# Will this change to a Trainium2 kernel pass its check?

The kernel runs 3 model parts in a row (retnet, t5enc, opt) on the 8 cores of one Trainium2 chip. It is written with Tile and Bass and kept as a source tree under src/, which a build step joins into one file. The check builds it, runs it in the instruction-level simulator with the race detector on, and compares the outputs with a reference. The source before the change passes.

## The change

~~~diff
--- a/src/common/gather.py
+++ b/src/common/gather.py
@@ -5,5 +5,6 @@
     out, slot = flat.rearrange("p (r f) -> p r f", r=CORES), env.exchange.slot()
     count = env.exchange.gather(out, mine.rearrange("p k t -> p (k t)"), slot)
     env.exchange.arrived(slot, count, out)
+    env.stream.yield_to(env.hidden[chunk.home])
     return Gathered(flat.rearrange("p (r k t) -> p r k t", r=CORES, k=KT), chunk)
 
--- a/src/common/loom.py
+++ b/src/common/loom.py
@@ -26,6 +26,9 @@
         for stage in stages:
             for us in stage:
                 self.step(us)
+    def some(self, stage, steps):
+        for _ in range(steps):
+            self.step(next(stage))
     def braid(self, *shares):
         live = [[0.0, total, stage] for stage, total in shares]
         while live:
--- a/src/common/stream.py
+++ b/src/common/stream.py
@@ -27,6 +27,7 @@
 class Stream:
     def __init__(self, env, loads):
         self.env, self.waiting, self.live, self.head, self.count = env, list(loads), [], 0, 0
+        self.behind = None
         self.lanes = [env.tc.alloc_semaphore(f"weights{i}") for i in range(LANES)]
     def room(self, need):
         if not self.live:
@@ -46,10 +47,17 @@
             self.issue(load)
             self.live.append(load)
     def issue(self, load):
-        lane = self.lanes[self.count % LANES]
+        nc, lane, tiles = self.env.nc, self.lanes[self.count % LANES], [load.tile]
         self.count += 1
-        with self.env.tc.tile_critical(name="weights", done={(lane, DONE): [load.tile]}):
-            self.env.nc.sync.dma_start(out=load.tile, in_=load.view()).then_inc(lane, DONE)
+        if self.behind is not None:
+            tiles.append(self.behind)
+        with self.env.tc.tile_critical(name="weights", done={(lane, DONE): tiles}):
+            if self.behind is not None:
+                nc.sync.keepalive_nop([nc.sync.lower_ap(self.behind)])
+            nc.sync.dma_start(out=load.tile, in_=load.view()).then_inc(lane, DONE)
+        self.behind = None
+    def yield_to(self, tile):
+        self.behind = tile
     def free(self, load):
         load.freed = True
         while self.live and self.live[0].freed:
--- a/src/common/vectors.py
+++ b/src/common/vectors.py
@@ -1,8 +1,8 @@
 from src.common.kinds import BF16, F32, P
 GROUPS = (
     ("retnet_g_a", 1, 16), ("retnet_g_m", 1, 16), ("t5enc_g_a", 1, 16), ("t5enc_g_m", 1, 16),
-    ("opt_g_a", 2, 16), ("opt_b_a", 2, 16),
-    ("opt_g_m", 2, 16), ("opt_b_m", 2, 16), ("opt_b_o", 2, 16), ("opt_b_down", 2, 16),
+    (None, 4, 16),
+    ("opt_g_a", 2, 16), ("opt_b_a", 2, 16), ("opt_g_m", 2, 16), ("opt_b_m", 2, 16), ("opt_b_o", 2, 16), ("opt_b_down", 2, 16),
     ("opt_b_up", 2, 8), ("opt_b_q", 2, 2), ("opt_b_k", 2, 2), ("opt_b_v", 2, 2),
 )
 class Vectors:
@@ -19,7 +19,7 @@
         nc.vector.memset(rows_in, 0.0)
         for name, layers, rows in GROUPS:
             first = self.where[name][0] - b * P
-            if 0 <= first < P:
+            if name and 0 <= first < P:
                 src = env.ins[name]
                 src = src.rearrange("l (m p) -> (l m) p", p=P) if layers > 1 else src.rearrange("(m p) -> m p", p=P)
                 nc.scalar.dma_start(out=rows_in[first : first + layers * rows, :], in_=src)
@@ -28,6 +28,10 @@
         turned = self.env.arena.bank(self.bank, [P, P], BF16)
         self.env.nc.tensor.transpose(turned, rows_in, self.env.const.identity)
         self.env.nc.vector.tensor_copy(self.cols[:, b * P : (b + 1) * P], turned)
+    def later(self, b):
+        rows_in = self.load(b)
+        yield 12.0
+        self.turn(b, rows_in)
     def get(self, name, layer=0):
         first, rows = self.where[name]
         return self.cols[:, first + layer * rows : first + (layer + 1) * rows]
--- a/src/retnet/ingest.py
+++ b/src/retnet/ingest.py
@@ -40,6 +40,7 @@
     for j in range(chunk.tiles):
         src = env.ins["retnet_x"][chunk.tile_cols(j), :].rearrange("(r t) f -> r t f", r=CORES)
         nc.gpsimd.dma_start(out=rows[j * GRAIN : (j + 1) * GRAIN, :], in_=src[bass.ds(pid, 1), :, :].rearrange("r t f -> (r t) f"))
+    yield 8.0
     turned = arena.bank(bank, [P, KT, chunk.own], BF16)
     for k in range(KT):
         nc.tensor.transpose(turned[:, k, :], rows[:, k * P : (k + 1) * P], env.const.identity[: chunk.own, : chunk.own])
--- a/src/retnet/layer.py
+++ b/src/retnet/layer.py
@@ -5,29 +5,28 @@
 from src.common.project_out import partial_sums
 from src.common.residual import streams
 from src.common.settle import to_hidden, to_layer
-from src.retnet import ingest, mlp, project, tables
+from src.retnet import ingest, mlp, project
 from src.retnet.config import CHUNKS, EPS
 from src.retnet.plan import VT, Buffers, Weights
 from src.retnet.retention import Retention
+from src.retnet.tables import Tables
 NORM_BANK, STAT_BANK, OUT_BANK = 7, 6, 6
 class Retnet:
     def __init__(self, env, weights):
         self.env, self.w, self.bufs = env, weights, Buffers(env)
         self.evac, self.x = Evac(env.nc), streams(env, CHUNKS)
-        self.turn = Banks(env.arena, (4, 5, 6))
+        self.turn, self.tables = Banks(env.arena, (4, 5, 6)), Tables(env, self.bufs)
         self.hidden, self.attention = [None, None], [None, None]
         self.first, self.second = [None, None], [None, None]
     def gain(self, name):
         return self.env.vectors.get(name)
-    def tables(self):
-        tables.rotation(self.env, self.bufs, self.turn)
-        tables.decay(self.env, self.bufs)
+    def own_stream(self):
+        for c in CHUNKS:
+            yield from ingest.own_rows(self.env, c, self.x[c.index], 7)
     def load_rows(self, c):
         return ingest.load_rows(self.env, c)
     def ingest(self, c, rows):
         self.hidden[c.index] = yield from ingest.normed(self.env, c, rows, self.gain("retnet_g_a"), self.turn, self.evac)
-    def own_rows(self, c):
-        return ingest.own_rows(self.env, c, self.x[c.index], 7)
     def project(self, c, part):
         h, banks, last = self.hidden[c.index], self.env.banks, c is CHUNKS[-1]
         if part in ("q", "k"):
--- a/src/retnet/tables.py
+++ b/src/retnet/tables.py
@@ -1,25 +1,30 @@
 from src.common.kinds import ACT, ALU, BF16, F32, I32, P
 from src.retnet.config import KEY_SCALE, TOKENS
-def rotation(env, bufs, banks):
-    nc = env.nc
-    for i, (name, out) in enumerate((("retnet_cos", bufs.cos), ("retnet_sin", bufs.sin))):
-        rows = env.arena.sbuf("att", [P, TOKENS // P, P], BF16, bufs.temp + i * 1536)
-        nc.scalar.dma_start(out=rows, in_=env.ins[name].rearrange("(n p) c -> p n c", p=P))
-        turned = banks.take([P, TOKENS], BF16)
-        for n in range(TOKENS // P):
-            nc.tensor.transpose(turned[:, n * P : (n + 1) * P], rows[:, n, :], env.const.identity)
-        nc.vector.tensor_copy(out, turned)
-def decay(env, bufs):
-    nc = env.nc
-    gap = env.arena.sbuf("att", [P, TOKENS], I32, bufs.temp)
-    nc.gpsimd.iota(gap, pattern=[[1, TOKENS]], base=0, channel_multiplier=-1)
-    wide = env.arena.sbuf("att", [P, TOKENS], F32, bufs.temp + 4 * TOKENS)
-    nc.vector.tensor_scalar(wide, gap, 0, None, op0=ALU.max)
-    rate = env.arena.sbuf("att", [P, 1], BF16, bufs.temp + 8 * TOKENS)
-    nc.scalar.dma_start(out=rate, in_=env.ins["retnet_log_decay"][:].partition_broadcast(P))
-    rate32 = env.arena.sbuf("att", [P, 1], F32, bufs.temp + 8 * TOKENS + 32)
-    nc.vector.tensor_copy(rate32, rate)
-    nc.scalar.activation(wide, wide, ACT.Exp, scale=rate32)
-    nc.vector.tensor_scalar(wide, wide, KEY_SCALE, None, op0=ALU.mult)
-    nc.gpsimd.affine_select(bufs.fade, wide, pattern=[[1, TOKENS]], compare_op=ALU.is_ge, fill=0.0, base=0, channel_multiplier=-1)
+class Tables:
+    def __init__(self, env, bufs):
+        self.env, self.bufs = env, bufs
+        tile = lambda shape, dtype, at: env.arena.sbuf("att", shape, dtype, bufs.temp + at)
+        self.rows = [tile([P, TOKENS // P, P], BF16, i * 1536) for i in range(2)]
+        self.gap, self.wide = tile([P, TOKENS], I32, 3072), tile([P, TOKENS], F32, 3072 + 4 * TOKENS)
+        self.rate, self.rate32 = tile([P, 1], BF16, 9216), tile([P, 1], F32, 9248)
+    def load(self):
+        nc, ins = self.env.nc, self.env.ins
+        for rows, name in zip(self.rows, ("retnet_cos", "retnet_sin")):
+            nc.scalar.dma_start(out=rows, in_=ins[name].rearrange("(n p) c -> p n c", p=P))
+        nc.scalar.dma_start(out=self.rate, in_=ins["retnet_log_decay"][:].partition_broadcast(P))
+        nc.gpsimd.iota(self.gap, pattern=[[1, TOKENS]], base=0, channel_multiplier=-1)
+    def rotation(self, banks):
+        nc = self.env.nc
+        for rows, out in zip(self.rows, (self.bufs.cos, self.bufs.sin)):
+            turned = banks.take([P, TOKENS], BF16)
+            for n in range(TOKENS // P):
+                nc.tensor.transpose(turned[:, n * P : (n + 1) * P], rows[:, n, :], self.env.const.identity)
+            nc.vector.tensor_copy(out, turned)
+    def decay(self):
+        nc, wide = self.env.nc, self.wide
+        nc.vector.tensor_scalar(wide, self.gap, 0, None, op0=ALU.max)
+        nc.vector.tensor_copy(self.rate32, self.rate)
+        nc.scalar.activation(wide, wide, ACT.Exp, scale=self.rate32)
+        nc.vector.tensor_scalar(wide, wide, KEY_SCALE, None, op0=ALU.mult)
+        nc.gpsimd.affine_select(self.bufs.fade, wide, pattern=[[1, TOKENS]], compare_op=ALU.is_ge, fill=0.0, base=0, channel_multiplier=-1)
 
--- a/src/schedule.py
+++ b/src/schedule.py
@@ -39,36 +39,35 @@
     ret = Retnet(env, weights[0])
     env.stream = Stream(env, [x for w in weights for x in w.loads])
     rows = [ret.load_rows(a)]
+    gains = vectors.load(0)
+    ret.tables.load()
     env.stream.pump(1)
     rows.append(ret.load_rows(b))
     env.stream.pump()
-    first = vectors.load(0)
-    vectors.turn(0, first)
+    vectors.turn(0, gains)
     loom.run(ret.ingest(a, rows[0]))
-    ret.tables()
+    ret.tables.rotation(ret.turn)
     loom.braid((ret.project(a, "q"), 6.3), (ret.ingest(b, rows[1]), 3.2))
-    loom.run(ret.project(a, "k"), ret.project(a, "v"), ret.project(a, "gate"))
     env.pid = env.nc.gpsimd.partition_id()
-    for c in LONG:
-        ret.own_rows(c)
-    for i in (1, 2):
-        vectors.turn(i, vectors.load(i))
-    loom.run(ret.scores(a), ret.project(b, "q"), ret.mix(a))
+    loom.spawn(ret.own_stream())
+    loom.run(ret.project(a, "k"))
+    ret.tables.decay()
+    loom.run(ret.project(a, "v"), ret.project(a, "gate"), ret.scores(a), ret.project(b, "q"), ret.mix(a))
     norm = loom.spawn(ret.head_norm(a))
-    loom.run(ret.project(b, "k"))
+    loom.run(ret.project(b, "k"), ret.project(b, "v"))
     loom.join(norm)
     loom.run(ret.project_out(a))
     to_a = loom.spawn(ret.settle(a))
-    loom.run(ret.project(b, "v"), ret.project(b, "gate"), ret.scores(b))
+    for i in (1, 2):
+        loom.spawn(vectors.later(i))
+    loom.run(ret.project(b, "gate"), ret.scores(b), ret.mix(b))
+    norm = loom.spawn(ret.head_norm(b))
     up = ret.up(a, loom.join(to_a))
-    loom.step(next(up))
-    loom.run(ret.mix(b))
-    norm = loom.spawn(ret.head_norm(b))
-    loom.run(up)
+    loom.some(up, 3)
     loom.join(norm)
     loom.run(ret.project_out(b))
     to_b = loom.spawn(ret.settle(b))
-    loom.run(ret.down(a))
+    loom.run(up, ret.down(a))
     done_a = loom.spawn(ret.finish(a))
     loom.run(ret.up(b, loom.join(to_b)), ret.down(b))
     done_b = loom.spawn(ret.finish(b))
@@ -85,28 +84,50 @@
     for part in "kv":
         loom.run(t5.project(b, hid, part, env.banks))
     loom.braid((t5.attend(a), 20), (t5.project(b, hid, "q", side), 6.3))
-    loom.run(t5.project_out(a, side))
+    attend = t5.attend(b)
+    out = t5.project_out(a, side)
+    for _ in range(8):
+        loom.some(out, 2)
+        loom.some(attend, 1)
     to_a = loom.spawn(t5.settle(a))
-    loom.run(t5.attend(b), t5.project_out(b, side))
+    loom.run(out, attend, t5.project_out(b, side))
     to_b = loom.spawn(t5.settle(b))
     loom.run(t5.gated(a, loom.join(to_a), env.banks), t5.down(a, env.banks))
     done_a = loom.spawn(t5.finish(a))
-    loom.run(t5.gated(b, loom.join(to_b), env.banks), t5.down(b, env.banks))
-    done_b = loom.spawn(t5.finish(b))
-    hidden = loom.join(done_a)
+    loom.run(t5.gated(b, loom.join(to_b), env.banks))
+    opt_layers(env, weights[1:], t5, done_a)
+def opt_layers(env, weights, t5, done):
+    loom = env.loom
+    a, b = SHORT
+    hidden = loom.join(done)
     bufs = opt_plan.Buffers(env)
-    for i in range(2):
-        hidden = opt_layer(env, Opt(env, i, weights[1 + i], t5.opt_x, bufs), hidden)
+    filler = t5.down(LONG[1], env.banks)
+    first, second = (Opt(env, i, weights[i], t5.opt_x, bufs) for i in range(2))
+    for part in "kvq":
+        loom.run(first.project(a, hidden[0], part))
+    loom.braid((first.attend(a), 8), (all_parts(first, b, hidden[1]), 6.3))
+    loom.run(first.project_out(a))
+    to_a = loom.spawn(first.settle(a))
+    loom.braid((first.attend(b), 4), (take(filler, 5), 5))
+    loom.run(first.project_out(b))
+    to_b = loom.spawn(first.settle(b))
+    loom.run(filler)
+    loom.spawn(t5.finish(LONG[1]))
+    hidden = mlp(loom, first, (to_a, to_b))
+    tasks = []
+    for c in SHORT:
+        loom.run(all_parts(second, c, loom.join(hidden[c.index])), second.attend(c), second.project_out(c))
+        tasks.append(loom.spawn(second.settle(c)))
+    mlp(loom, second, tasks)
     while loom.tasks:
         loom.join(loom.tasks[0])
-def opt_layer(env, opt, hidden):
-    loom, tasks = env.loom, []
-    for c in SHORT:
-        h = hidden[c.index] if not hasattr(hidden[c.index], "gen") else loom.join(hidden[c.index])
-        for part in "kvq":
-            loom.run(opt.project(c, h, part))
-        loom.run(opt.attend(c), opt.project_out(c))
-        tasks.append(loom.spawn(opt.settle(c)))
+def all_parts(opt, c, hidden):
+    for part in "kvq":
+        yield from opt.project(c, hidden, part)
+def take(stage, steps):
+    for _ in range(steps):
+        yield next(stage)
+def mlp(loom, opt, tasks):
     out = []
     for c in SHORT:
         loom.run(opt.up(c, loom.join(tasks[c.index])), opt.down(c))
~~~

## Review

The diff turns src/retnet/tables.py into a class Tables that takes its tiles in its constructor at bufs.temp plus offsets up to 9248, and moves decay after the k projection. Which bytes lie at bufs.temp and what else does src/retnet/plan.py place there?

~~~text
$ cat -n src/retnet/plan.py | sed -n '1,70p'
1	from src.common.arena import Carve
2	from src.common.kinds import BF16, F32, P
3	from src.common.stream import Panels
4	from src.retnet.config import CHUNKS, TOKENS, VALUE
5	VT, TILES = VALUE // P, TOKENS // P
6	class Weights:
7	    def __init__(self, ins):
8	        get = lambda w, width: Panels(ins[f"retnet_{w}"][:, :], width)
9	        self.q, self.k, self.v, self.gate = (get(w, 256) for w in ("w_q", "w_k", "w_v", "w_g"))
10	        self.o, self.up, self.down = get("w_o", 512), get("w_up", 256), get("w_down", 512)
11	        self.loads = [x for w in (self.q, self.k, self.v, self.gate, self.o, self.up, self.down) for x in w.loads]
12	class Buffers:
13	    def __init__(self, env):
14	        act = Carve(env.arena, "act")
15	        pair = lambda: [act.tile([P, TOKENS], BF16) for _ in range(2)]
16	        self.q, self.k = pair(), pair()
17	        self.v = act.tile([P, TILES, VALUE], BF16)
18	        self.gate = act.tile([P, VT, TOKENS], BF16)
19	        self.mix = [act.tile([P, VT, c.width], BF16) for c in CHUNKS]
20	        self.hid = [act.tile([P, VT, c.width], BF16) for c in CHUNKS]
21	        att = Carve(env.arena, "att")
22	        self.cos, self.sin = att.tile([P, TOKENS], BF16), att.tile([P, TOKENS], BF16)
23	        self.fade = att.tile([P, TOKENS], F32)
24	        self.temp = att.at
25	        self.rows = att.at + 10496
26	        self.squares = self.temp
~~~

src/retnet/plan.py lines 21-26 put cos, sin and fade first in the att area, then temp at att.at, rows at att.at plus 10496, and squares equal to temp. The diff moves decay, which writes fade, behind project(a, "k"). Does src/retnet/project.py read fade, or write at temp, in the q and k projections?

~~~text
$ cat -n src/retnet/project.py | sed -n '1,60p'
1	from src.common.kinds import ACT, ALU, F32, KT, P
2	from src.common.loom import pe_us
3	from src.common.mm import chain
4	from src.common.tokens import natural_order
5	from src.retnet.config import VALUE
6	def rotated(env, panels, hidden, out, bufs, banks, last):
7	    nc, arena, chunk = env.nc, env.arena, hidden.chunk
8	    panel, raw = panels.loads[0], []
9	    for half in range(2):
10	        bank = banks.take([P, chunk.width], F32)
11	        chain(nc, natural_order(bank, chunk.tiles), [(panel.tile[:, k, half::2], hidden.natural(k)) for k in range(KT)])
12	        raw.append(bank)
13	        if half == 0:
14	            yield pe_us(KT, chunk.width)
15	    if last:
16	        env.stream.free(panel)
17	    cos, sin = bufs.cos[:, chunk.cols], bufs.sin[:, chunk.cols]
18	    temp = [arena.sbuf("att", [P, chunk.width], F32, bufs.temp + i * 1536) for i in range(4)]
19	    nc.vector.tensor_tensor(temp[0], raw[0], cos, ALU.mult)
20	    nc.vector.tensor_tensor(temp[1], raw[1], sin, ALU.mult)
21	    nc.gpsimd.tensor_tensor(out[0][:, chunk.cols], temp[0], temp[1], ALU.subtract)
22	    nc.vector.tensor_tensor(temp[2], raw[1], cos, ALU.mult)
23	    nc.vector.tensor_tensor(temp[3], raw[0], sin, ALU.mult)
24	    nc.gpsimd.tensor_tensor(out[1][:, chunk.cols], temp[2], temp[3], ALU.add)
25	    yield pe_us(KT, chunk.width)
26	def values(env, panels, hidden, bufs, banks, last):
27	    nc, chunk = env.nc, hidden.chunk
28	    half = VALUE // 2
29	    for j in range(chunk.tiles):
30	        n = chunk.first_tile + j
31	        bank = banks.take([P, VALUE], F32)
32	        for side in range(2):
33	            chain(nc, bank[:, side * half : (side + 1) * half], [(hidden.block(k, j), panels.loads[side].tile[:, k, :]) for k in range(KT)])
34	            if last and j == chunk.tiles - 1:
35	                env.stream.free(panels.loads[side])
36	            yield pe_us(KT, half)
37	        stat = env.arena.sbuf("att", [P, 2], F32, bufs.temp + 6144 + n * 32)
38	        wide = env.arena.sbuf("att", [P, VALUE], F32, bufs.temp + 6400 + n % 2 * 2048)
39	        nc.scalar.activation(wide, bank, ACT.Copy, accum_out=stat[:, 0:1])
40	        nc.vector.tensor_scalar(stat[:, 1:2], stat[:, 0:1], 1.0 / VALUE, None, op0=ALU.mult)
41	        nc.gpsimd.tensor_scalar(bufs.v[:, n, :], wide, stat[:, 1:2], None, op0=ALU.subtract)
42	def gates(env, panels, hidden, bufs, banks, last):
43	    nc, chunk = env.nc, hidden.chunk
44	    for m in range(VALUE // P):
45	        bank = banks.take([P, chunk.width], F32)
46	        chain(nc, natural_order(bank, chunk.tiles), [(panels.column(k, m), hidden.natural(k)) for k in range(KT)])
47	        env.stream.used(panels, m, last)
48	        nc.scalar.activation(bufs.gate[:, m, chunk.cols], bank, ACT.Silu)
49	        yield pe_us(KT, chunk.width)
~~~

Rotation temps fill 1536 bytes apart from temp, so temp[2] starts at 3072, the start of gap, which Tables.load fills by iota and decay reads only after the q and k projections. What is TOKENS in src/retnet/config.py, which decides where gap ends?

~~~text
$ grep -rnE . src/retnet/config.py
1:from src.common.tokens import LONG
2:CHUNKS = LONG
3:TOKENS = 768
4:KEY = 256
5:VALUE = 512
6:HIDDEN = 512
7:EPS, HEAD_EPS = 1e-6, 1e-5
8:KEY_SCALE = 0.0625
~~~

src/retnet/project.py line 18 obtains its temps through arena.sbuf, and the diff obtains gap the same way in the constructor. How does src/common/arena.py, named by the import in line 1 of src/retnet/plan.py, treat a new tile that overlaps an older one still to be read?

~~~text
$ cat -n src/common/arena.py | sed -n '1,60p'
1	from src.common.kinds import P, size_of
2	REGIONS = (
3	    ("ring", 65536),
4	    ("hidden0", 12288),
5	    ("hidden1", 12288),
6	    ("recv0", 12288),
7	    ("recv1", 12288),
8	    ("send", 15360),
9	    ("resid", 6144),
10	    ("norm", 16448),
11	    ("act", 30720),
12	    ("att", 21504),
13	    ("const", 6144),
14	)
15	BANK = 2048
16	class Arena:
17	    def __init__(self, sbuf, psum):
18	        self.pools, self.at, self.count = (sbuf, psum), {}, 0
19	        base = 0
20	        for name, size in REGIONS:
21	            self.at[name] = (base, size)
22	            base += size
23	        self.total = base
24	    def sbuf(self, region, shape, dtype, at=0):
25	        base, size = self.at[region]
26	        need = size_of(dtype)
27	        for n in shape[1:]:
28	            need *= n
29	        assert at + need <= size, (region, shape, at, need, size)
30	        return self._tile(self.pools[0], shape, dtype, base + at)
31	    def bank(self, index, shape, dtype):
32	        return self._tile(self.pools[1], shape, dtype, index * BANK)
33	    def _tile(self, pool, shape, dtype, offset):
34	        assert shape[0] <= P
35	        self.count += 1
36	        name = f"t{self.count}"
37	        return pool.tile(list(shape), dtype, name=name, tag=name, bufs=1, offset=offset)
38	class Carve:
39	    def __init__(self, arena, region, at=0):
40	        self.arena, self.region, self.at = arena, region, at
41	    def tile(self, shape, dtype):
42	        t = self.arena.sbuf(self.region, shape, dtype, self.at)
43	        need = size_of(dtype)
44	        for n in shape[1:]:
45	            need *= n
46	        self.at += -(-need // 32) * 32
47	        return t
48	class Banks:
49	    def __init__(self, arena, indices):
50	        self.arena, self.indices, self.turn = arena, indices, 0
51	    def take(self, shape, dtype):
52	        self.turn += 1
53	        return self.arena.bank(self.indices[(self.turn - 1) % len(self.indices)], shape, dtype)
~~~

TOKENS is 768, and src/common/arena.py line 37 asks the pool for a tile at a fixed offset, without any check of overlap. Tables.load now runs before ret.ingest(a). Does src/retnet/ingest.py write at squares, which equals temp, or at other bytes of the Tables tiles?

~~~text
$ cat -n src/retnet/ingest.py | sed -n '1,60p'
1	from concourse import bass
2	from src.common.hidden import Local
3	from src.common.kinds import ACT, ALU, BF16, CORES, F32, KT, MODEL, P
4	from src.common.loom import pe_us
5	from src.common.rsqrt import rsqrt
6	from src.common.tokens import GRAIN
7	from src.retnet.config import EPS
8	ROWS_AT = (("send", 0), ("act", 18432))
9	def load_rows(env, chunk):
10	    rows = []
11	    for j in range(chunk.tiles):
12	        region, at = ROWS_AT[chunk.index]
13	        rows.append(env.arena.sbuf(region, [P, MODEL], BF16, at + j * 4096))
14	        env.nc.sync.dma_start(out=rows[j], in_=env.ins["retnet_x"][chunk.tile_cols(j), :])
15	    return rows
16	def normed(env, chunk, rows, gain, banks, evac):
17	    nc, arena, count = env.nc, env.arena, chunk.tiles
18	    stat = arena.sbuf("norm", [P, 4, count], F32, chunk.index * 64)
19	    for j, x in enumerate(rows):
20	        junk, total = arena.sbuf("norm", [P, MODEL], BF16, 1024 + j % 2 * 4096), stat[:, 0, j : j + 1]
21	        if j % 2:
22	            nc.vector.scalar_tensor_tensor(junk, x, 1.0, x, op0=ALU.mult, op1=ALU.mult, accum_out=total)
23	        else:
24	            nc.scalar.activation(junk, x, ACT.Square, accum_out=total)
25	    nc.vector.tensor_scalar(stat[:, 1, :], stat[:, 0, :], 1.0 / MODEL, EPS, op0=ALU.mult, op1=ALU.add)
26	    rsqrt(nc, stat[:, 2, :], stat[:, 1, :], stat[:, 3, :])
27	    for j, x in enumerate(rows):
28	        nc.vector.tensor_scalar(x, x, stat[:, 2, j : j + 1], None, op0=ALU.mult)
29	    out = env.hidden[chunk.index].rearrange("p (k t) -> p k t", k=KT)
30	    for k in range(KT):
31	        turned = banks.take([P, chunk.width], BF16)
32	        for j in range(count):
33	            nc.tensor.transpose(turned[:, j * P : (j + 1) * P], rows[j][:, k * P : (k + 1) * P], env.const.identity)
34	        evac.scaled(out[:, k, :], turned, gain[:, k : k + 1])
35	        yield pe_us(count, P)
36	    return Local(out, chunk)
37	def own_rows(env, chunk, x, bank):
38	    nc, arena, pid = env.nc, env.arena, env.pid
39	    rows = arena.sbuf("norm", [chunk.own, MODEL], BF16, 9216)
40	    for j in range(chunk.tiles):
41	        src = env.ins["retnet_x"][chunk.tile_cols(j), :].rearrange("(r t) f -> r t f", r=CORES)
42	        nc.gpsimd.dma_start(out=rows[j * GRAIN : (j + 1) * GRAIN, :], in_=src[bass.ds(pid, 1), :, :].rearrange("r t f -> (r t) f"))
43	    turned = arena.bank(bank, [P, KT, chunk.own], BF16)
44	    for k in range(KT):
45	        nc.tensor.transpose(turned[:, k, :], rows[:, k * P : (k + 1) * P], env.const.identity[: chunk.own, : chunk.own])
46	    nc.vector.tensor_copy(x, turned)
~~~

The arena passes an explicit offset to pool.tile, and the diff leaves gap live while the temps of the rotation are allocated on its bytes. Where in lib/concourse does the Tile code take an offset and deal with a tile that overlaps another or is used after release?

~~~text
$ grep -rnE 'overlap|released|after.release|offset: int|offset=offset|stale' lib/concourse
(library or docs, not printed)
~~~

The lines of src/retnet/ingest.py show no access to squares or temp. The lib search pointed to the offset parameter of pool.tile in lib/concourse/tile_rust.pyi line 128. What do the docs say about tiles at fixed offsets, about a slot's waits and its release, and about use after reuse?

~~~text
$ grep -rnE 'offset=|fixed offset|releas|overlap' docs
(library or docs, not printed)
~~~

The docs search pointed to the Tile offsets section of docs/trainium-docs/programming-models/02-tile.md, lines 48 to 61, which states that overlapping tiles are allowed and waits are added. What does that section say of a tile that is accessed after a later tile has been written on its bytes, as gap would be?

~~~text
$ cat -n docs/trainium-docs/programming-models/02-tile.md | sed -n '36,100p'
(library or docs, not printed)
~~~

The Tile offsets section says that the first write of a tile waits for the last use of tiles written earlier on its bytes; so temp[2] waits for the gap read in decay, issued later. Does src/ keep the issue order or let Tile reorder, and where are the pools and TileContext made?

~~~text
$ grep -rnE 'manual_schedule|TileContext|tile_pool|priority|sbuf_pool|psum_pool|schedul' src
src/main.py:2:from src.schedule import run
src/schedule.py:21:        arena = Arena(stack.enter_context(tc.sbuf_pool(name="arena", bufs=1)), stack.enter_context(tc.psum_pool(name="banks", bufs=1)))
src/schedule.py:29:        stack.enter_context(tc.manual_schedule(engines=ENGINES))
~~~

src/schedule.py line 29 enters tc.manual_schedule with engines=ENGINES, and line 21 makes both pools. In what order do Tables, load, project(a, "q") and decay come with the hunk laid over these lines?

~~~text
$ cat -n src/schedule.py | sed -n '1,62p'
1	from contextlib import ExitStack
2	from src.common.arena import Arena, Banks
3	from src.common.boundary import SendRing
4	from src.common.consts import Consts
5	from src.common.env import Env
6	from src.common.exchange import Exchange
7	from src.common.kinds import BF16, CORES, ENGINES, KT, MODEL, P
8	from src.common.loom import Loom
9	from src.common.settle import Turn
10	from src.common.stream import Stream
11	from src.common.tokens import LONG, SHORT
12	from src.common.vectors import Vectors
13	from src.opt import plan as opt_plan
14	from src.opt.layer import Opt
15	from src.retnet import plan as retnet_plan
16	from src.retnet.layer import Retnet
17	from src.t5enc import plan as t5enc_plan
18	from src.t5enc.layer import T5enc
19	def run(tc, ins, outs):
20	    with ExitStack() as stack:
21	        arena = Arena(stack.enter_context(tc.sbuf_pool(name="arena", bufs=1)), stack.enter_context(tc.psum_pool(name="banks", bufs=1)))
22	        env = Env(tc, ins, outs, arena)
23	        flat = lambda name: arena.sbuf(name, [P, CORES * KT * 48], BF16)
24	        env.hidden, env.recv = [flat(f"hidden{c}") for c in range(2)], [flat(f"recv{c}") for c in range(2)]
25	        chunks = (LONG, LONG, SHORT)
26	        env.landing = [[env.nc.dram_tensor(f"rows{i}_{c.index}", [c.width, MODEL], BF16)[:, :] for c in chunks[i]] for i in range(3)]
27	        receives = [*env.hidden, *env.recv, *(t for pair in env.landing for t in pair)]
28	        env.exchange = stack.enter_context(Exchange(tc, receives, slots=80))
29	        stack.enter_context(tc.manual_schedule(engines=ENGINES))
30	        env.loom, env.turn, env.sends = Loom(), Turn(), SendRing(arena)
31	        env.banks = Banks(arena, (0, 1, 2, 3))
32	        program(env)
33	def program(env):
34	    loom = env.loom
35	    weights = [retnet_plan.Weights(env.ins), t5enc_plan.Weights(env.ins), *(opt_plan.Weights(env.ins, i) for i in range(2))]
36	    a, b = LONG
37	    env.const = Consts(env)
38	    env.vectors = vectors = Vectors(env, bank=7)
39	    ret = Retnet(env, weights[0])
40	    env.stream = Stream(env, [x for w in weights for x in w.loads])
41	    rows = [ret.load_rows(a)]
42	    env.stream.pump(1)
43	    rows.append(ret.load_rows(b))
44	    env.stream.pump()
45	    first = vectors.load(0)
46	    vectors.turn(0, first)
47	    loom.run(ret.ingest(a, rows[0]))
48	    ret.tables()
49	    loom.braid((ret.project(a, "q"), 6.3), (ret.ingest(b, rows[1]), 3.2))
50	    loom.run(ret.project(a, "k"), ret.project(a, "v"), ret.project(a, "gate"))
51	    env.pid = env.nc.gpsimd.partition_id()
52	    for c in LONG:
53	        ret.own_rows(c)
54	    for i in (1, 2):
55	        vectors.turn(i, vectors.load(i))
56	    loom.run(ret.scores(a), ret.project(b, "q"), ret.mix(a))
57	    norm = loom.spawn(ret.head_norm(a))
58	    loom.run(ret.project(b, "k"))
59	    loom.join(norm)
60	    loom.run(ret.project_out(a))
61	    to_a = loom.spawn(ret.settle(a))
62	    loom.run(ret.project(b, "v"), ret.project(b, "gate"), ret.scores(b))
~~~

src/schedule.py wraps the kernel in manual_schedule, so the order of the vector engine decides between a hoisted gap read and a cycle. What do the docs say that manual_schedule fixes, and what happens when an instruction waits for a later one on its own engine?

~~~text
$ grep -rnE 'manual_schedule|Deadlock detected' docs/trainium-docs/programming-models
(library or docs, not printed)
~~~

Line 206 of the Tile page says the compile stops with a deadlock when an instruction needs a slot that a later one on the same manually ordered engine frees. Line 184 says listed engines keep the written order. Does ENGINES contain the vector engine, and how are the kinds, chunk width and LONG in src/common set?

~~~text
$ grep -rnE 'ENGINES|EngineType|LONG|SHORT|def width|width|GRAIN =' src/common
src/common/tokens.py:2:GRAIN = P // CORES
src/common/tokens.py:6:        self.first, self.width, self.own = first_tile * P, tiles * P, tiles * GRAIN
src/common/tokens.py:8:        return homes[self.home][:, self.at : self.at + KT * self.width]
src/common/tokens.py:11:        return slice(self.first, self.first + self.width)
src/common/tokens.py:14:LONG = (Chunk(0, 0, 3, 0), Chunk(1, 3, 3, 1))
src/common/tokens.py:15:SHORT = (Chunk(0, 0, 2, 0), Chunk(1, 2, 1, 0, 2 * P * KT))
src/common/stream.py:9:        self.k, self.width = src.shape[0] // P, cols.stop - cols.start
src/common/stream.py:10:        self.nbytes = self.k * self.width * 2
src/common/stream.py:15:    def __init__(self, src, width):
src/common/stream.py:16:        self.width = width
src/common/stream.py:17:        self.loads = [Load(src, slice(c, min(c + width, src.shape[1]))) for c in range(0, src.shape[1], width)]
src/common/stream.py:19:        i, c = divmod(m * P, self.width)
src/common/stream.py:22:        i, c = divmod((m + 1) * P, self.width)
src/common/stream.py:45:            load.tile = self.env.arena.sbuf("ring", [P, load.k, load.width], BF16, at)
src/common/project_out.py:10:            bank = banks.take([P, chunk.width], F32)
src/common/project_out.py:16:            yield pe_us(len(acts), chunk.width)
src/common/kinds.py:6:ENGINE = mybir.EngineType
src/common/kinds.py:7:ENGINES = {ENGINE.PE, ENGINE.Activation, ENGINE.DVE, ENGINE.Pool, ENGINE.SP}
src/common/attention.py:36:        width = unit.key_tiles * P // parts
src/common/attention.py:37:        bank = self.env.arena.bank(self.score_banks[turn % len(self.score_banks)], [P, parts, 512], F32)[:, :, :width]
src/common/attention.py:44:        out = self.tile([P, parts, width], BF16, 192 + turn % BUFS * 2 * self.keys)
src/common/heads.py:20:    bank = banks.take([P, chunk.width], F32)
src/common/heads.py:31:        yield pe_us(KT, hidden.chunk.width)
src/common/heads.py:40:        yield pe_us(KT, hidden.chunk.width)
src/common/heads.py:45:        flat = heads.v_flat[m][:, : chunk.width]
src/common/heads.py:50:        yield pe_us(KT, chunk.width)
~~~

ENGINES in src/common/kinds.py line 7 holds DVE and Pool, so their written order is kept; both chunks have 3 tiles. gap spans 3072 to 3072 + 4 * 768 = 6144 and temp[2] starts at 3072. Its vector write stands before the vector read of gap in decay, yet must wait for it. Does the build stop on this cycle?

## Verdict

1. The change issues the iota into gap in Tables.load, before ingest, and reads gap in decay, after project(a, "q") and project(a, "k").
2. Before, src/schedule.py line 48 ran rotation and decay together, so gap had its last use before src/retnet/project.py line 18 placed the temps.
3. Now gap (temp + 3072 to temp + 6144) is live across project(a, "q"). Both temp[2], at 2 * 1536 = 3072, and temp[3], at 4608, lie on its bytes.
4. The Tile page (lines 48 and 206) makes a first write wait for the last use of tiles written earlier on its bytes. src/schedule.py line 29 with src/common/kinds.py line 7 keeps the written order on DVE. The DVE write of temp[2] (project.py line 22) waits for the DVE read of gap in decay, which stands behind it. This cycle weighs most: deadlock at build.
5. The rotation rows (0 and 1536) are transposed before temp[0] and temp[1] are written; that order is sound. wide (6144 to 9216) and rate lie above the four temps; values, at 6144 and up, meets them, and it follows decay.
6. Not followed up: the weight DMA held behind hidden by yield_to and keepalive_nop, bank 7 shared by own_stream and vectors.later, the shifted GROUPS, and the reordered t5enc and opt stages. None of them can remove the cycle of step 4.

Forecast: deadlock.

## The check

~~~text
tile_stack_retnet_t5enc_opt.py: 43 modules, 1382 lines
E   concourse.bass_interp.DeadlockException: Deadlock detected!
E   Tile t129_813 (needed by I-8913, InstRemoteWaitInc from src/common/stream.py:54) is waiting for a slot of tag 't129' (without tag= or offset=, a tile's tag is its name) of pool 'arena' (bufs=1); live tiles on the bytes of that tag's free slots: t36_162.
E   Tile t94_463 (needed by I-464, InstMatmult from src/retnet/ingest.py:33) is waiting for a slot of tag 't94' (without tag= or offset=, a tile's tag is its name) of pool 'banks' (bufs=1); live tiles on the bytes of that tag's free slots: t91_448.
E   Tile t89_440 (needed by I-445, InstTensorTensor from src/retnet/project.py:22) is waiting for a slot of tag 't89' (without tag= or offset=, a tile's tag is its name) of pool 'arena' (bufs=1); live tiles on the bytes of that tag's free slots: t28_142.
E   If tiles on the same bytes must be live at the same time, give one of them other bytes, for example with offset= or a larger ring window.
Core 0 deadlocked waiting for tile slot t129_813 (space=SB, bytes=1048576, tag=Some("t129_arena_95")) in I-8913
Core 0 deadlocked waiting for tile slot t94_463 (space=PSUM, bytes=262144, tag=Some("t94_banks_98")) in I-464
Core 0 deadlocked waiting for tile slot t89_440 (space=SB, bytes=196608, tag=Some("t89_arena_95")) in I-445
(cores stuck: [0]; every core's waits and its program are in check.log)
1 failed
~~~

## Finding the cause

The output confirms the vector wait at src/retnet/project.py line 22 on tile t28_142; stream.py line 54 and ingest.py line 33 also stand stuck. Which tiles of the att area could a moved gap meet, according to each placement in src/?

~~~text
$ grep -rnE '"att"|bufs\.(temp|rows|squares)' src
src/retnet/tables.py:6:        tile = lambda shape, dtype, at: env.arena.sbuf("att", shape, dtype, bufs.temp + at)
src/retnet/project.py:18:    temp = [arena.sbuf("att", [P, chunk.width], F32, bufs.temp + i * 1536) for i in range(4)]
src/retnet/project.py:37:        stat = env.arena.sbuf("att", [P, 2], F32, bufs.temp + 6144 + n * 32)
src/retnet/project.py:38:        wide = env.arena.sbuf("att", [P, VALUE], F32, bufs.temp + 6400 + n % 2 * 2048)
src/retnet/plan.py:21:        att = Carve(env.arena, "att")
src/retnet/retention.py:19:            faded = self.env.arena.sbuf("att", [P, chunk.width], BF16, bufs.rows + r * 768)
src/retnet/retention.py:26:        self.square = arena.sbuf("att", [P, VT, chunk.width], BF16, bufs.squares)
src/common/arena.py:12:    ("att", 21504),
src/common/attention.py:16:        return self.env.arena.sbuf("att", shape, dtype, self.at + at)
src/t5enc/plan.py:21:        att = Carve(env.arena, "att")
~~~

In check.log, which tiles or instructions are named besides t28_142, and do t36_162 and t91_448 hang on the same cycle or form one of their own?

~~~text
$ grep -rnE 't28_142|t36_162|t91_448|t89_440' check.log
61288:Core 0 deadlocked waiting for tile slot t89_440 (space=SB, bytes=196608, tag=Some("t89_arena_95")) in instruction I-445
62932:I-165:  SP DMACopy out=[sym_ap(t36_162)] in=[sym_ap(retnet_w_q)] queue=qSPDynamicHW mode=Copy oob_is_err=True cce_op=AluOpType.bypass single_packet=False dst_dge_shape=(262144, 4, 512, 16, 1048576, 32, 0, 1) ant_dge_precooked=False  update:S[weights0]+=16 layer=timed_kernel
66255:E   Tile t129_813 (needed by I-8913, InstRemoteWaitInc from src/common/stream.py:54) is waiting for a slot of tag 't129' (without tag= or offset=, a tile's tag is its name) of pool 'arena' (bufs=1); live tiles on the bytes of that tag's free slots: t36_162.
66256:E   Tile t94_463 (needed by I-464, InstMatmult from src/retnet/ingest.py:33) is waiting for a slot of tag 't94' (without tag= or offset=, a tile's tag is its name) of pool 'banks' (bufs=1); live tiles on the bytes of that tag's free slots: t91_448.
66257:E   Tile t89_440 (needed by I-445, InstTensorTensor from src/retnet/project.py:22) is waiting for a slot of tag 't89' (without tag= or offset=, a tile's tag is its name) of pool 'arena' (bufs=1); live tiles on the bytes of that tag's free slots: t28_142.
~~~

The check.log lines show I-445 waiting for tile slot t89_440, and they name no further wait for t36_162 or t91_448, so a second cycle is not excluded. The grep shows the att users: the rotation temps end at temp + 6144. Does moving only gap above rate32 let the build finish?

The message names t89_440, needed by I-445 from src/retnet/project.py line 22, held up by live tile t28_142. That line writes temp[2], at bufs.temp + 2 * 1536 = 3072. The change placed gap at bufs.temp + 3072, up to 6144, wrote it in Tables.load and read it in decay, which now follows project(a, "q") and project(a, "k"). DVE keeps its written order (src/schedule.py line 29, src/common/kinds.py line 7), so I-445 waits for a gap read that stands behind it on DVE. Moving decay behind the projections set this off. The waits on t36_162 and t91_448 are likely consequences, since the matrix and weight work stands behind the stuck rotation.

~~~diff
--- a/src/retnet/tables.py
+++ b/src/retnet/tables.py
@@ -5,7 +5,7 @@
         self.env, self.bufs = env, bufs
         tile = lambda shape, dtype, at: env.arena.sbuf("att", shape, dtype, bufs.temp + at)
         self.rows = [tile([P, TOKENS // P, P], BF16, i * 1536) for i in range(2)]
-        self.gap, self.wide = tile([P, TOKENS], I32, 3072), tile([P, TOKENS], F32, 3072 + 4 * TOKENS)
+        self.gap, self.wide = tile([P, TOKENS], I32, 9280), tile([P, TOKENS], F32, 3072 + 4 * TOKENS)
         self.rate, self.rate32 = tile([P, 1], BF16, 9216), tile([P, 1], F32, 9248)
     def load(self):
         nc, ins = self.env.nc, self.env.ins
~~~

The tile-slot deadlock at src/retnet/project.py line 22 should disappear, because gap at 9280 to 12352 meets none of the four temps and its later sharers are written behind decay. The check likely passes; a cycle through src/common/stream.py line 54 remains possible.

~~~text
tile_stack_retnet_t5enc_opt.py: 43 modules, 1382 lines
Relative error of output 0 in the simulator: 5.062e-03
Relative error of output 1 in the simulator: 6.643e-03
Relative error of output 2 in the simulator: 8.049e-03
1 passed
~~~

## Why

The change fills gap in Tables.load and reads it in decay, behind project(a, "q") and project(a, "k"). gap lay at bufs.temp + 3072 to 6144, on the bytes of temp[2] and temp[3] from src/retnet/project.py line 18. src/schedule.py line 29, with ENGINES, keeps DVE in written order: the write of temp[2] at line 22 needed gap's bytes, and the gap read that would free them stood behind it. The build stopped with I-445 waiting for t89_440. Moving gap alone to 9280 let the check pass, so the waits named at src/common/stream.py line 54 and src/retnet/ingest.py line 33 needed no edit of their own. In these versions, the build held where DVE's read of gap was written before the projection temps' writes on its bytes or gap shared none with them, and failed where neither was so.

Read before the verdict: src/retnet/plan.py:1-70, src/retnet/project.py:1-60, src/common/arena.py:1-60, src/retnet/ingest.py:1-60, docs/trainium-docs/programming-models/02-tile.md:36-100, src/schedule.py:1-62.
